# Will this change to a Trainium2 kernel pass its check?

The kernel runs 3 model parts in a row (bertl, olmo1, exaone) on the 8 cores of one Trainium2 chip. It is written with Tile and Bass and kept as a source tree under src/, which a build step joins into one file. The check builds it, runs it in the instruction-level simulator with the race detector on, and compares the outputs with a reference. The source before the change passes.

## The change

~~~diff
--- a/src/bertl/config.py
+++ b/src/bertl/config.py
@@ -5,4 +5,5 @@
 GROUPS = (("A", A), ("B", B))
 VECTORS = ("b_o", "b_down", "g_a", "b_a", "g_m", "b_m")
 SPREAD = VECTORS[2:]
+CHUNKS = {"A": ("A0", "A1"), "B": ("B0",)}
 
--- a/src/bertl/ffn.py
+++ b/src/bertl/ffn.py
@@ -1,21 +1,25 @@
-from src.bertl.config import A, B
+from src.bertl.config import A, B, CHUNKS
 from src.common.base import ACT, P
 from src.common.order import end
 def up(k, name):
     nc, t, g = k.nc, k.t, A if name == "A" else B
     made, done = k.pe[0], k.ac[0]
-    xg, hid, n = t[f"b_xg{name}"], t[f"b_hid{name}"], 8 * g.tok
+    hid, n, blocks = t[f"b_hid{name}"], 8 * g.tok, g.width // P
+    tiles = [[(q * blocks + b, f"b_xg{chunk}", (b % 2) * P + q * g.tok) for b in range(2 * i, 2 * i + 2) for q in range(g.parts)] for i, chunk in enumerate(CHUNKS[name])]
+    order = [(j, x) for x in tiles[0] for j in range(4)] if len(tiles) > 1 else []
+    order += [(j, x) for j in range(4) for x in tiles[-1]]
+    left = [8] * 4
     with k.section(f"b_up{name}") as ends:
-        for j in range(4):
-            bank = k.bank[j]
-            for kt in range(8):
-                q, b = divmod(kt, g.width // P)
-                at = b * P + q * g.tok
-                ins = nc.tensor.matmul(bank[:, 0:n], t["b_wup"][:, kt, j::4], xg[:, :, at : at + g.tok], start=kt == 0, stop=kt == 7)
-            made.up(ins)
-            nc.scalar.wait_ge(made.sem, j + 1)
-            done.up(nc.scalar.activation(hid[:, j, :], bank[:, 0:n], ACT.Gelu_apprx_tanh, bias=t["b_bup"][:, j : j + 1], scale=1.0))
-        end(ends, made, xg, t["b_wup"])
+        for i, (j, (kt, xg, at)) in enumerate(order):
+            ins = nc.tensor.matmul(k.bank[j][:, 0:n], t["b_wup"][:, kt, j::4], t[xg][:, :, at : at + g.tok], start=left[j] == 8, stop=left[j] == 1)
+            left[j] -= 1
+            if name == "A" and not i:
+                k.pe[1].up(ins)
+            if not left[j]:
+                made.up(ins)
+                nc.scalar.wait_ge(made.sem, j + 1)
+                done.up(nc.scalar.activation(hid[:, j, :], k.bank[j][:, 0:n], ACT.Gelu_apprx_tanh, bias=t["b_bup"][:, j : j + 1], scale=1.0))
+        end(ends, made, *(t[f"b_xg{chunk}"] for chunk in CHUNKS[name]), t["b_wup"])
         end(ends, done, hid, t["b_bup"], *k.bank[0:4])
 def down(k, name):
     nc, t, g = k.nc, k.t, A if name == "A" else B
--- a/src/bertl/out.py
+++ b/src/bertl/out.py
@@ -1,4 +1,4 @@
-from src.bertl.config import EPS, GROUPS, VECTORS
+from src.bertl.config import CHUNKS, EPS, GROUPS, VECTORS
 from src.common import rows, vectors
 from src.common.order import end
 BANKS = {"A": (0, 1, 2), "B": (3, 4, 5)}
@@ -33,8 +33,11 @@
         rowz = bank[:, 0 : g.width]
         mean, rstd = rows.stats(k, rowz, g, tmp[:], sbank, EPS)
         rows.apply(k, x1[:], rowz, mean, rstd, t[f"b_g_a{name}"][:], t[f"b_b_a{name}"][:], z[:])
-        rows.flip(k, t[f"b_x1t{name}"][:], x1[:], fbank, g.width)
-        end(ends, ve, z, x1, tmp, t[f"b_x1t{name}"], bank, sbank, fbank, t[f"b_g_a{name}"], t[f"b_b_a{name}"], t["eps5"])
+        outs = [t[f"b_x1t{n}"] for n in CHUNKS[name]]
+        rows.flip(k, outs, x1[:], fbank, g.width)
+        for i, out in enumerate(reversed(outs)):
+            end(ends, ve, out, at=ve.n - i)
+        end(ends, ve, z, x1, tmp, bank, sbank, fbank, t[f"b_g_a{name}"], t[f"b_b_a{name}"], t["eps5"])
         end(ends, pe, t["ident"], t[g.mean])
         end(ends, k.po[2], t["half"])
 
--- a/src/bertl/plan.py
+++ b/src/bertl/plan.py
@@ -25,13 +25,13 @@
         size = g.width * 2
         rows += [
             (f"b_z{n}", (195 if a else 197) * KB, (P, g.width), F32, "b_out", "b_close"),
-            (f"b_xg{n}", (51 if a else 59) * KB, (P, 8, g.width), BF, "b_out", "b_down"),
             (f"b_hid{n}", (63 if a else 67) * KB, (P, 4, 8 * g.tok), BF, "b_up", "b_down"),
             (f"b_x1{n}", 93 * KB + (0 if a else 1024), (P, g.width), BF, "b_out", "b_close"),
-            (f"b_x1t{n}", 94 * KB + (512 if a else 1536), (P, g.width), BF, "b_out", "b_up"),
             (f"b_st{n}", 98 * KB + (0 if a else 64), (P, 12), F32, "b_out", "b_close"),
             (f"b_y0{n}", 204 * KB + (0 if a else 1024), (P, g.width), BF, "b_close", "o_out"),
         ]
+    for i, n in enumerate(("A0", "A1", "B0")):
+        rows += [(f"b_x1t{n}", 94 * KB + 512 * (i + 1), (P, 256), BF, "b_out", "b_up"), (f"b_xg{n}", (51 + 4 * i) * KB, (P, 8, 256), BF, "b_out", "b_down")]
     for i, (n, g) in enumerate(GROUPS):
         rows += [(f"b_yp{n}", (69 + 8 * i) * KB, (P, 8, 8 * g.tok), BF, "b_down", "b_close")]
         rows += [(f"b_yg{n}", (81 + 8 * i) * KB, (P, 8, 8 * g.tok), BF, "b_down", "b_close")]
--- a/src/common/rows.py
+++ b/src/common/rows.py
@@ -35,14 +35,15 @@
         ve.up(nc.vector.tensor_scalar(out, scratch, rstd, None, ALU.mult))
     else:
         ve.up(nc.vector.scalar_tensor_tensor(out, scratch, rstd, bias, ALU.mult, ALU.add))
-def flip(k, out, src, bank, width):
+def flip(k, outs, src, bank, width):
     nc, t, ve, pe = k.nc, k.t, k.ve[3], k.pe[3]
-    n = width // 128
+    n = width // 128 // len(outs)
     to = bank[:].bitcast(src.dtype)
-    nc.tensor.wait_ge(ve.sem, ve.n)
-    for b in range(n):
-        ins = nc.tensor.transpose(to[:, b * 128 : b * 128 + 128], src[:, b * 128 : b * 128 + 128], t["ident"][:])
-    pe.up(ins)
-    nc.vector.wait_ge(pe.sem, pe.n)
-    ve.up(nc.vector.tensor_copy(out, to[:, 0 : n * 128]))
+    after(nc.tensor, ve)
+    for i, out in enumerate(outs):
+        for b in range(i * n, i * n + n):
+            ins = nc.tensor.transpose(to[:, b * 128 : b * 128 + 128], src[:, b * 128 : b * 128 + 128], t["ident"][:])
+        pe.up(ins)
+        after(nc.vector, pe)
+        ve.up(nc.vector.tensor_copy(out[:], to[:, i * n * 128 : (i + 1) * n * 128]))
 
--- a/src/exaone/attend.py
+++ b/src/exaone/attend.py
@@ -23,6 +23,8 @@
     best, total, new, inv = (sm[:, i : i + 1] for i in range(4))
     both, last = [k.bank[6], k.bank[7]], k.bank[4]
     with k.section("e_scores") as ends:
+        ac.up(nc.scalar.activation(t["junk"][:], t["half"][:], ACT.Exp))
+        end(ends, ac, t["junk"], t["half"])
         for b in range(B):
             for par in range(2):
                 e = slice(par * 64, par * 64 + 64)
--- a/src/olmo1/enter.py
+++ b/src/olmo1/enter.py
@@ -10,8 +10,9 @@
         mean, rstd = rows.stats(k, y[:], ENTRY, t["o_st0"][:], k.bank[2], EPS)
         after(nc.vector, k.po[2])
         ve.up(nc.vector.tensor_scalar(n0[:], y[:], mean, rstd, ALU.subtract, ALU.mult))
-        rows.flip(k, t["o_nt"][:], n0[:], k.bank[5], 512)
-        end(ends, ve, y, n0, t["o_nt"], t["o_st0"], k.bank[2], k.bank[5], t["eps6"])
+        rows.flip(k, [t["o_nt0"], t["o_nt1"]], n0[:], k.bank[5], 512)
+        end(ends, ve, t["o_nt0"], at=ve.n - 1)
+        end(ends, ve, y, n0, t["o_nt1"], t["o_st0"], k.bank[2], k.bank[5], t["eps6"])
         end(ends, pe, t["ident"], t["mean2"])
         end(ends, k.po[2], t["half"])
 def residual(k):
--- a/src/olmo1/ffn.py
+++ b/src/olmo1/ffn.py
@@ -1,31 +1,32 @@
 from src.common.base import ACT, ALU, P
 from src.common.order import after, end
+TILES = [[(4 * q + 2 * c + b, b * P + q * 32) for q in range(4) for b in range(2)] for c in range(2)]
+def step(k, name, n, j, bank, chunk, i):
+    kt, at = TILES[chunk][i]
+    w = k.t[f"o_w{n}{kt // 2}"][:, kt % 2, j * P : (j + 1) * P]
+    return k.nc.tensor.matmul(bank[:, 0:256], w, k.t[f"o_hg{name}{chunk}"][:, :, at : at + 32], start=not chunk and not i, stop=bool(chunk) and i == 7)
 def project(k, name, n, j, bank):
-    for kt in range(16):
-        q, b = divmod(kt, 4)
-        at = b * P + q * 32
-        ins = k.nc.tensor.matmul(bank[:, 0:256], k.t[f"o_w{n}{kt // 2}"][:, kt % 2, j * P : (j + 1) * P], k.t[f"o_hg{name}"][:, :, at : at + 32], start=kt == 0, stop=kt == 15)
+    for chunk in range(2):
+        for i in range(8):
+            ins = step(k, name, n, j, bank, chunk, i)
     return ins
-def several(k, name, n, blocks, banks, made):
-    first = None
-    for kt in range(16):
-        q, b = divmod(kt, 4)
-        at = b * P + q * 32
-        for j, bank in zip(blocks, banks):
-            ins = k.nc.tensor.matmul(bank[:, 0:256], k.t[f"o_w{n}{kt // 2}"][:, kt % 2, j * P : (j + 1) * P], k.t[f"o_hg{name}"][:, :, at : at + 32], start=kt == 0, stop=kt == 15)
-            first = first or ins
-            if kt == 15:
-                made.up(ins)
-    return first
 def gates_first(k, name):
     nc, t = k.nc, k.t
     made, acted, done = k.pe[0], k.ac[0], k.ve[0]
     with k.section(f"o_gates{name}") as ends:
-        k.pe[1].up(several(k, name, "g", range(4), k.bank[0:4], made))
+        for i in range(8):
+            for j in range(4):
+                ins = step(k, name, "g", j, k.bank[j], 0, i)
+                if not i and not j:
+                    k.pe[1].up(ins)
         for j in range(8):
             if j >= 4:
                 nc.tensor.wait_ge(acted.sem, j - 3)
                 made.up(project(k, name, "g", j, k.bank[j % 4]))
+            else:
+                for i in range(8):
+                    ins = step(k, name, "g", j, k.bank[j], 1, i)
+                made.up(ins)
             nc.scalar.wait_ge(made.sem, j + 1)
             acted.up(nc.scalar.activation(t["o_sgA"][:, j, :], k.bank[j % 4][:, 0:256], ACT.Silu))
         end(ends, made, *(t[f"o_wg{i}"] for i in range(8)))
@@ -35,13 +36,13 @@
             nc.vector.wait_ge(made.sem, j + 9)
             nc.vector.wait_ge(acted.sem, j + 1)
             done.up(nc.vector.tensor_tensor(t["o_hid"][:, j, :], k.bank[j % 4][:, 0:256], t["o_sgA"][:, j, :], ALU.mult))
-        end(ends, made, t[f"o_hg{name}"], *(t[f"o_wu{i}"] for i in range(8)))
+        end(ends, made, t[f"o_hg{name}0"], t[f"o_hg{name}1"], *(t[f"o_wu{i}"] for i in range(8)))
         end(ends, done, t["o_sgA"], t["o_hid"], *k.bank[0:4])
 def gate_up(k, name, lo, hi):
     nc, t = k.nc, k.t
     made = {"g": k.pe[0], "u": k.pe[1]}
     acted, done = k.ac[0], k.ve[0]
-    hg, hid, sg = t[f"o_hg{name}"], t["o_hid"], t["o_sg"]
+    hid, sg = t["o_hid"], t["o_sg"]
     with k.section(f"o_up{name}{lo}") as ends:
         used = set()
         for u in range(lo, hi):
@@ -62,7 +63,7 @@
                     after(nc.vector, acted)
                 done.up(nc.vector.tensor_tensor(hid[:, j, :], bank[:, 0:256], sg[:, j % 2, :], ALU.mult))
         last = made["gu"[(hi - 1) % 2]]
-        end(ends, last, hg)
+        end(ends, last, t[f"o_hg{name}0"], t[f"o_hg{name}1"])
         for n in {n for n, _ in used}:
             end(ends, made[n], *(t[f"o_w{n}{i}"] for i in range(8)))
             end(ends, acted if n == "g" else done, sg, *(k.bank[b] for m, b in used if m == n))
--- a/src/olmo1/loads.py
+++ b/src/olmo1/loads.py
@@ -12,11 +12,11 @@
 def output(k, lo, hi, gate=None):
     wo = k.ins["olmo1_w_o"]
     k.stream.feed(f"o_wo{lo}", [(k.t[f"o_wo{i}"], [(k.t[f"o_wo{i}"][:], wo[i * P : (i + 1) * P, :])]) for i in range(lo, hi)], gate=gate, piece=512)
-def hidden(k, n, lo, hi, gate=None, piece=2048):
+def hidden(k, n, which, gate=None, piece=2048):
     src = k.ins["olmo1_w_gate" if n == "g" else "olmo1_w_up"]
-    tiles = [k.t[f"o_w{n}{i}"] for i in range(lo, hi)]
-    parts = [[(x[:, j, :], src[(2 * i + j) * P : (2 * i + j + 1) * P, :]) for j in range(2)] for i, x in zip(range(lo, hi), tiles)]
-    k.stream.feed(f"o_w{n}{lo}", list(zip(tiles, parts)), gate=gate, piece=piece)
+    tiles = [k.t[f"o_w{n}{i}"] for i in which]
+    parts = [[(x[:, j, :], src[(2 * i + j) * P : (2 * i + j + 1) * P, :]) for j in range(2)] for i, x in zip(which, tiles)]
+    k.stream.feed(f"o_w{n}{which[0]}", list(zip(tiles, parts)), gate=gate, piece=piece)
 def gain(k):
     k.stream.feed("o_vec", [(k.t["o_vec"], [(k.t["o_vec"][:], k.ins["olmo1_g_m"][:].rearrange("(q c) -> q c", q=G.parts))])])
 def down(k, gate=None):
--- a/src/olmo1/out.py
+++ b/src/olmo1/out.py
@@ -30,8 +30,9 @@
         rows.apply(k, h2[:], bank[:], mean, rstd, t["o_gm"][:], None, t["o_u"][:])
         after(nc.scalar, ve)
         kept.up(nc.scalar.copy(x1[:], bank[:]))
-        rows.flip(k, t[f"o_ht{name}"][:], h2[:], fbank, 512)
-        end(ends, ve, h2, tmp, t[f"o_ht{name}"], sbank, fbank, t["o_u"], t["o_gm"], t["eps6"])
+        rows.flip(k, [t[f"o_ht{name}0"], t[f"o_ht{name}1"]], h2[:], fbank, 512)
+        end(ends, ve, t[f"o_ht{name}0"], at=ve.n - 1)
+        end(ends, ve, h2, tmp, t[f"o_ht{name}1"], sbank, fbank, t["o_u"], t["o_gm"], t["eps6"])
         end(ends, kept, x1, bank)
         end(ends, pe, t["ident"], t["mean4"])
         end(ends, k.po[2], t["half"])
--- a/src/olmo1/plan.py
+++ b/src/olmo1/plan.py
@@ -1,14 +1,14 @@
 from src.common.arena import KB
 from src.common.base import BF, F32, P
 def table():
-    raw = (("q", 111, "b_up", "b_close"), ("k", 139, "b_up", "b_close"), ("v", 131, "b_close", "o_enter"))
+    raw = (("q", 119, "b_up", "b_close"), ("k", 139, "b_up", "b_close"), ("v", 131, "b_close", "o_enter"))
     rows = [(f"o_raw{n}", at * KB, (P, 16, 256), BF, first, last) for n, at, first, last in raw]
     rows += [("o_wf", 163 * KB, (P, 8, 768), BF, "b_out", "o_qkv"), ("o_fold", 127 * KB, (P, 4, 256), F32, "b_out", "o_enter")]
     rows += [(f"o_cs{i}", (179 + i) * KB, (P, 4, P), BF, "start", "b_flip") for i in range(2)]
     rows += [("vecs", 181 * KB, (48, P), BF, "start", "b_flip"), ("cols", 205 * KB + 512, (P, 48), F32, "b_flip", "end")]
     rows += [("o_cst", 193 * KB, (P, 2, 512), BF, "b_flip", "o_qkv")]
-    rows += [("o_n0", 96 * KB, (P, 512), BF, "b_close", "o_enter"), ("o_nt", 97 * KB, (P, 512), BF, "b_close", "o_enter")]
-    rows += [("o_ng", 175 * KB, (P, 8, 512), BF, "o_enter", "o_qkv")]
+    rows += [("o_n0", 96 * KB, (P, 512), BF, "b_close", "o_enter"), *((f"o_nt{i}", 97 * KB + 512 * i, (P, 256), BF, "b_close", "o_enter") for i in range(2))]
+    rows += [(f"o_ng{i}", (175 + 4 * i) * KB, (P, 8, 256), BF, "o_enter", "o_qkv") for i in range(2)]
     rows += [("o_rope", 183 * KB, (P, 4, 512), BF, "o_qkv", "o_qkv")]
     rows += [(f"o_{n}{h}", (187 + 2 * h + i) * KB, (P, 512), BF, "o_qkv", "o_attend") for h in range(2) for i, n in enumerate("qk")]
     rows += [("o_v", 191 * KB, (P, 4, 256), BF, "o_qkv", "o_attend")]
@@ -17,7 +17,7 @@
     rows += [("o_mix", 198 * KB, (P, 8, 2, 64), BF, "o_attend", "o_out"), ("o_got", 200 * KB, (P, 8, 2, 64), BF, "o_attend", "o_out")]
     rows += [("o_sm", 205 * KB + 704, (P, 2, 4), F32, "o_attend", "o_attend"), ("o_inv", 205 * KB + 736, (P, 4, 2), BF, "o_attend", "o_attend")]
     rows += [("o_st0", 205 * KB + 768, (P, 12), F32, "b_close", "o_enter")]
-    rows += [(f"o_wo{i}", (99 + 4 * i) * KB, (P, 2048), BF, "b_close" if i < 3 else "o_qkv", "o_out") for i in range(16)]
+    rows += [(f"o_wo{i}", (99 + 4 * i) * KB, (P, 2048), BF, "b_up" if i < 4 else "b_close" if i < 5 else "o_qkv", "o_out") for i in range(16)]
     rows += [(f"o_wg{i}", (35 + 4 * i) * KB, (P, 2, 1024), BF, "o_qkv", "o_upB") for i in range(8)]
     rows += [(f"o_wu{i}", (67 + 4 * i) * KB, (P, 2, 1024), BF, "o_ffnA", "o_upB") for i in range(8)]
     rows += [(f"o_wd{j}", (99 + 4 * j) * KB, (P, 2048), BF, "o_ffnA", "o_downB") for j in range(8)]
@@ -30,8 +30,8 @@
             (f"o_yd{n}", (202 + i) * KB, (P, 512), BF, "o_enter", "o_out"),
             (f"o_x1{n}", (167 + 2 * i) * KB, (P, 512), F32, "o_out", "o_close" + n),
             (f"o_h2{n}", (171 + i) * KB, (P, 512), BF, "o_out", "o_out"),
-            (f"o_ht{n}", (173 + i) * KB, (P, 512), BF, "o_out", "o_ffnA"),
-            (f"o_hg{n}", (176 + 8 * i) * KB, (P, 8, 512), BF, "o_out", "o_ffnA" if n == "A" else "o_upB"),
+            *((f"o_ht{n}{c}", (173 + i) * KB + 512 * c, (P, 256), BF, "o_out", "o_ffnA") for c in range(2)),
+            *((f"o_hg{n}{c}", (176 + 8 * i + 4 * c) * KB, (P, 8, 256), BF, "o_out", "o_ffnA" if n == "A" else "o_upB") for c in range(2)),
             (f"o_st{n}", 205 * KB + 832 + 64 * i, (P, 12), F32, "o_out", "o_out"),
         ]
     rows += [("o_y1A", 164 * KB, (P, 512), BF, "o_closeA", "end"), ("o_allA", 51 * KB, (P, 8, 512), BF, "e_out", "end")]
--- a/src/olmo1/qkv.py
+++ b/src/olmo1/qkv.py
@@ -7,39 +7,43 @@
     made, swapped, valued, _ = k.pe
     raw, out_v = k.ac[0], k.ac[1]
     first, turned = k.ve[0], k.ve[1]
-    ng, wf, cst = t["o_ng"], t["o_wf"], t["o_cst"]
+    wf, cst = t["o_wf"], t["o_cst"]
     rope = t["o_rope"]
     qbank, sbank, vbank = [k.bank[i] for i in (0, 1, 4, 5)], [k.bank[i] for i in (6, 7)], [k.bank[i] for i in (2, 3)]
     with k.section("o_qkv") as ends:
-        def project(u):
+        def tiles(chunk):
+            return [(4 * q + 2 * chunk + b, b * 128 + q * 64) for b in range(2) for q in range(2)]
+        def project(u, chunk):
             h, n = TURNED[u]
             col = (0 if n == "q" else 256) + 128 * h
-            for kt in range(8):
-                q, b = divmod(kt, 4)
-                at = b * 128 + q * 64
-                ins = nc.tensor.matmul(qbank[u][:], wf[:, kt, col : col + 128], ng[:, :, at : at + 64], start=kt == 0, stop=kt == 7)
-            made.up(ins)
-        def values(i):
+            for i, (kt, at) in enumerate(tiles(chunk)):
+                ins = nc.tensor.matmul(qbank[u][:], wf[:, kt, col : col + 128], t[f"o_ng{chunk}"][:, :, at : at + 64], start=not chunk and not i, stop=bool(chunk) and i == 3)
+            return ins
+        def values(i, chunk):
             for r in range(4):
                 part = slice(r % 2 * 64, r % 2 * 64 + 64)
-                for kt in range(8):
-                    q, b = divmod(kt, 4)
-                    at = b * 128 + q * 64
-                    ins = nc.tensor.matmul(vbank[i][part, r // 2 * 256 : r // 2 * 256 + 256], ng[:, 4 * i + r, at : at + 64], wf[:, kt, 512:768], start=kt == 0, stop=kt == 7)
-            valued.up(ins)
+                for j, (kt, at) in enumerate(tiles(chunk)):
+                    first = not chunk and not j and r < 2
+                    ins = nc.tensor.matmul(vbank[i][part, r // 2 * 256 : r // 2 * 256 + 256], t[f"o_ng{chunk}"][:, 4 * i + r, at : at + 64], wf[:, kt, 512:768], start=first, stop=bool(chunk) and j == 3, skip_group_check=True)
+            return ins
         def swap(u):
             nc.tensor.wait_ge(raw.sem, u + 1)
             if u >= 2:
                 nc.tensor.wait_ge(turned.sem, u - 1)
             swapped.up(nc.tensor.matmul(sbank[u % 2][:], t["swap"][:], rope[:, u % 2, :], start=True, stop=True))
-        project(0)
-        project(1)
-        values(0)
+        k.pe[3].up(project(0, 0))
+        for u in range(1, 4):
+            project(u, 0)
+        for i in range(2):
+            values(i, 0)
+        made.up(project(0, 1))
+        made.up(project(1, 1))
+        valued.up(values(0, 1))
         swap(0)
         swap(1)
-        values(1)
-        project(2)
-        project(3)
+        valued.up(values(1, 1))
+        made.up(project(2, 1))
+        made.up(project(3, 1))
         swap(2)
         swap(3)
         k.ac[2].up(nc.scalar.activation(t["junk"][:], t["half"][:], ACT.Exp))
@@ -63,8 +67,7 @@
             k.ve[2].up(second)
             nc.vector.wait_ge(k.ve[2].sem, u + 1)
             turned.up(nc.vector.tensor_tensor(t[f"o_{n}{h}"][:], rope[:, 2, :], rope[:, 3, :], ALU.add))
-        end(ends, swapped, ng, wf, t["swap"])
-        end(ends, valued, ng, wf)
+        end(ends, swapped, t["o_ng0"], t["o_ng1"], wf, t["swap"])
         end(ends, raw, *qbank)
         end(ends, out_v, t["o_v"], *vbank)
         end(ends, turned, rope, cst, *sbank, *(t[f"o_{n}{h}"] for h, n in TURNED))
--- a/src/schedule.py
+++ b/src/schedule.py
@@ -1,6 +1,6 @@
 from src.bertl import attend as b_attend, close as b_close, ffn as b_ffn, flip as b_flip, loads as b_loads, out as b_out
 from src.bertl import plan as b_plan
-from src.bertl.config import GROUPS
+from src.bertl.config import CHUNKS, GROUPS
 from src.common import consts
 from src.common.base import BF
 from src.common.exchange import gather, meeting, scatter
@@ -36,14 +36,15 @@
         scatter(m, 0, t["b_got"][:], t["b_mix"][:])
     b_out.spread(k, ("g_a", "b_a"))
     b_out.project(k)
-    with meeting(k, [t["b_xgA"], t["b_xgB"]]) as m:
+    with meeting(k, [t[f"b_xg{c}"] for c in ("A0", "A1", "B0")]) as m:
         for i, (n, g) in enumerate(GROUPS):
             b_out.norm(k, n, g)
-            gather(m, i, t[f"b_xg{n}"][:], t[f"b_x1t{n}"][:])
+            for j, c in enumerate(CHUNKS[n]):
+                gather(m, 2 * i + j, t[f"b_xg{c}"][:], t[f"b_x1t{c}"][:])
     b_out.spread(k, ("g_m", "b_m"))
     bridge(k, 7, 16)
-    o_loads.projections(k, "qk", gate=(k.pe[0], 1))
-    e_loads.past(k, "k")
+    o_loads.projections(k, "qk", gate=(k.pe[1], 1))
+    o_loads.output(k, 0, 4)
     b_ffn.up(k, "A")
     with meeting(k, [t["b_ygA"], t["b_ygB"]]) as m:
         for i, n in enumerate("AB"):
@@ -53,11 +54,12 @@
             scatter(m, i, t[f"b_yg{n}"][:], t[f"b_yp{n}"][:])
             o_fold.run(k, "qk"[i])
     o_loads.projections(k, "v", gate=(k.pe[1], 1))
-    o_loads.output(k, 0, 3)
+    o_loads.output(k, 4, 5)
     b_close.run(k, "A")
-    with meeting(k, [t["o_ng"]]) as m:
+    with meeting(k, [t["o_ng0"], t["o_ng1"]]) as m:
         o_enter.run(k)
-        gather(m, 0, t["o_ng"][:], t["o_nt"][:])
+        for c in range(2):
+            gather(m, c, t[f"o_ng{c}"][:], t[f"o_nt{c}"][:])
     b_close.run(k, "B")
     o_enter.residual(k)
     o_fold.run(k, "v")
@@ -65,8 +67,8 @@
 def olmo1(k):
     t = k.t
     o_loads.gain(k)
-    o_loads.output(k, 3, 16, gate=(k.pe[0], 1))
-    o_loads.hidden(k, "g", 0, 4, piece=512)
+    o_loads.output(k, 5, 16, gate=(k.pe[3], 1))
+    o_loads.hidden(k, "g", (0, 2, 4, 6), piece=512)
     o_qkv.run(k)
     y0 = {n: k.nc.dram_tensor(f"y0{n}", [8, 128, g.width], BF) for n, g in GROUPS}
     with meeting(k, list(y0.values()), "first0") as m:
@@ -77,15 +79,17 @@
         scatter(m, 0, t["o_got"][:].rearrange("p r h c -> p r (h c)"), t["o_mix"][:].rearrange("p s h c -> p s (h c)"))
     o_out.spread(k)
     bridge(k, 7, 12)
+    e_loads.past(k, "k", gate=(k.pe[1], 1))
     o_out.project(k)
-    with meeting(k, [t["o_hgA"], t["o_hgB"]]) as m:
+    with meeting(k, [t[f"o_hg{n}{c}"] for n in "AB" for c in range(2)]) as m:
         for i, n in enumerate("AB"):
             o_out.norm(k, n)
-            gather(m, i, t[f"o_hg{n}"][:], t[f"o_ht{n}"][:])
+            for c in range(2):
+                gather(m, 2 * i + c, t[f"o_hg{n}{c}"][:], t[f"o_ht{n}{c}"][:])
     e_keys.run(k)
     bridge(k, 5, 6)
-    o_loads.hidden(k, "g", 4, 8, gate=(k.pe[1], 1))
-    o_loads.hidden(k, "u", 0, 8)
+    o_loads.hidden(k, "g", (1, 3, 5, 7), gate=(k.pe[1], 1))
+    o_loads.hidden(k, "u", range(8))
     o_loads.down(k)
     e_loads.queries(k)
     o_ffn.gates_first(k, "A")
@@ -101,11 +105,10 @@
         k.stores.put(k.outs[0][at : at + g.tok, col], own[part, :])
         rest = k.outs[0][at + g.tok : at + 8 * g.tok, col].rearrange("(r i) c -> r i c", i=g.tok)
         k.stores.put(rest, others[1:8, part, :])
-def send_rows(k, half=None):
+def send_rows(k, m, i, half=None):
     name, part = ("o_allA", slice(0, 128)) if half is None else (f"o_allB{half}", slice(64 * half, 64 * half + 64))
     to, src = k.t[name], o_close.target(k, "A" if half is None else "B", half)
-    with meeting(k, [to], "first_" + name) as m:
-        to_first(k, m, 0, to[:], lambda r: [(to[part, r, :], src[part, :])])
+    to_first(k, m, i, to[:], lambda r: [(to[part, r, :], src[part, :])])
 def store_rows(k, name, quarters):
     for q in quarters:
         part = slice(32 * q, 32 * q + 32)
@@ -118,7 +121,7 @@
 def group_b(k):
     t = k.t
     e_loads.small(k)
-    o_ffn.gate_up(k, "B", 0, 2)
+    o_ffn.gate_up(k, "B", 0, 4)
     o_close.run(k, "A", 0)
     o_close.run(k, "A", 1)
     with meeting(k, [t["e_xg"]], "e") as m:
@@ -126,48 +129,49 @@
         gather(m, 0, t["e_xg"][:], t["e_xs"][:])
     e_loads.past(k, "v", gate=(k.pe[0], 1))
     e_loads.tiles(k, "e_wo", "exaone_w_o")
-    o_ffn.gate_up(k, "B", 2, 5)
+    o_ffn.gate_up(k, "B", 4, 7)
     e_qkv.run(k)
-    o_ffn.gate_up(k, "B", 5, 8)
+    o_ffn.gate_up(k, "B", 7, 10)
     e_attend.turn(k)
-    o_ffn.gate_up(k, "B", 8, 9)
     e_attend.scores(k)
     e_loads.tiles(k, "e_wg", "exaone_w_gate")
     e_loads.up(k, 0, 3)
-    o_ffn.gate_up(k, "B", 9, 12)
+    o_ffn.gate_up(k, "B", 10, 14)
     e_attend.flip(k)
     e_attend.mix(k)
     e_loads.up(k, 3, 4)
-    o_ffn.gate_up(k, "B", 12, 13)
     with meeting(k, [t["e_parts0"]], "e") as m:
         e_out.partial(k, "a", "e_wo", 2, "e_mT")
         gather(m, 0, t["e_parts0"][:], t["e_part"][:])
-    o_ffn.gate_up(k, "B", 13, 16)
-    send_rows(k)
+    o_ffn.gate_up(k, "B", 14, 16)
+    with meeting(k, [t["o_allA"]], "first_A") as m:
+        send_rows(k, m, 0)
     e_loads.tiles(k, "e_wd", "exaone_w_down", gate=(k.pe[3], 1))
     store_rows(k, "A", range(4))
-    e_out.total(k, "a", "e_parts0")
-    o_ffn.down(k, "B", 0, 2)
-    e_out.add_norm(k, "a", 16)
     with meeting(k, [t["o_yg0"]]) as m:
-        o_ffn.down(k, "B", 2, 6)
-        e_ffn.run(k)
-        o_ffn.down(k, "B", 6, 8)
+        o_ffn.down(k, "B", 0, 3)
+        e_out.total(k, "a", "e_parts0")
+        o_ffn.down(k, "B", 3, 5)
+        e_out.add_norm(k, "a", 16)
+        o_ffn.down(k, "B", 5, 8)
         scatter(m, 0, t["o_yg0"][:], t["o_yp0"][:])
+    e_ffn.run(k)
+    o_ffn.down(k, "B", 8, 10)
     with meeting(k, [t["e_parts1"]], "e") as m:
         e_out.partial(k, "m", "e_wd", 4, "e_hid")
         gather(m, 0, t["e_parts1"][:], t["e_part"][:])
     with meeting(k, [t["o_yg1"]]) as m:
-        o_ffn.down(k, "B", 8, 12)
+        o_ffn.down(k, "B", 10, 14)
         o_close.run(k, "B", 0)
-        o_ffn.down(k, "B", 12, 16)
+        o_ffn.down(k, "B", 14, 16)
         scatter(m, 0, t["o_yg1"][:], t["o_yp1"][:])
-    send_rows(k, 0)
-    store_rows(k, "B", (0, 1))
-    e_out.total(k, "m", "e_parts1")
-    e_out.add_norm(k, "m", 32)
-    o_close.run(k, "B", 1)
-    send_rows(k, 1)
+    with meeting(k, [t["o_allB0"], t["o_allB1"]], "first_B") as m:
+        send_rows(k, m, 0, 0)
+        store_rows(k, "B", (0, 1))
+        e_out.total(k, "m", "e_parts1")
+        e_out.add_norm(k, "m", 32)
+        o_close.run(k, "B", 1)
+        send_rows(k, m, 1, 1)
     e_close.run(k)
     k.stores.put(k.outs[2][:, :], t["e_row"][:].rearrange("i h p c -> i (h p c)"))
     store_rows(k, "B", (2, 3))
~~~

## Review

The change splits gathered tiles into chunks, moves weight loads and merges meetings. What does the short helper exchange.py, on whose meeting, gather and scatter the change leans, say about meetings?

~~~text
$ grep -rnE . src/common/exchange.py
1:from contextlib import contextmanager
2:from src.common.base import GROUP
3:@contextmanager
4:def meeting(k, recvs, stream=None):
5:    with k.tc.collective(replica_groups=GROUP, shared_outs=[r[:] for r in recvs], sems=len(recvs), stream=stream) as cc:
6:        yield cc
7:def scatter(cc, i, recv, send):
8:    n = cc.remote_dma_broadcast_einops(recv, send, remote_sem=cc.sems[i], rearrange="R p S f -> S p R f")
9:    cc.wait_inc(cc.sems[i], n, acquire=[recv])
10:def gather(cc, i, recv, send):
11:    n = cc.remote_dma_broadcast_einops(recv, send, remote_sem=cc.sems[i], repeat="R p f -> S p R f")
12:    cc.wait_inc(cc.sems[i], n, acquire=[recv])
13:def gather_dram(cc, i, recv, send):
14:    n = cc.remote_dma_broadcast_einops(recv, send, remote_sem=cc.sems[i], repeat="R p f -> S R p f")
15:    cc.wait_inc(cc.sems[i], n, acquire=[recv])
~~~

exchange.py showed that meetings make one semaphore per receive tile. What does order.py do in end, with its argument at, and in after, on which the split tiles of the change rest for their release points?

~~~text
$ grep -rnE . src/common/order.py
1:from contextlib import contextmanager
2:class Count:
3:    def __init__(self, tc, name):
4:        self.sem, self.n, self.past = tc.alloc_semaphore(name), 0, 0
5:    def up(self, ins, by=1):
6:        ins.then_inc(self.sem, by)
7:        self.n += by
8:        return self.n
9:class Kit:
10:    def __init__(self, tc, ins, outs):
11:        self.tc, self.nc, self.ins, self.outs = tc, tc.nc, ins, outs
12:        for name, n in (("pe", 4), ("ac", 4), ("ve", 5), ("po", 3)):
13:            setattr(self, name, [Count(tc, f"{name}{i}") for i in range(n)])
14:        self.counts = [*self.pe, *self.ac, *self.ve, *self.po]
15:        self.t = {}
16:    @contextmanager
17:    def section(self, name):
18:        for c in self.counts:
19:            c.past, c.n = c.past + c.n, 0
20:        ends, done = [], {}
21:        with self.tc.tile_critical(name=name, done=done):
22:            yield ends
23:            for c in self.counts:
24:                if c.n:
25:                    done[c.sem, c.n] = []
26:            for c, n, tensors in ends:
27:                done.setdefault((c.sem, n), []).extend(x[:] for x in tensors)
28:def end(ends, count, *tensors, at=None):
29:    ends.append((count, count.n if at is None else at, tensors))
30:def after(engine, count):
31:    engine.wait_ge(count.sem, count.n)
~~~

order.py showed that section counts restart at 0 and that end releases at a count. Which sections and loads stand around each changed gate in src/schedule.py?

~~~text
$ cat -n src/schedule.py | sed -n '1,80p'
1	from src.bertl import attend as b_attend, close as b_close, ffn as b_ffn, flip as b_flip, loads as b_loads, out as b_out
2	from src.bertl import plan as b_plan
3	from src.bertl.config import GROUPS
4	from src.common import consts
5	from src.common.base import BF
6	from src.common.exchange import gather, meeting, scatter
7	from src.common.first import Stores, to_first
8	from src.common.warm import bridge
9	from src.exaone import attend as e_attend, close as e_close, ffn as e_ffn, keys as e_keys, loads as e_loads, out as e_out
10	from src.exaone import plan as e_plan, qkv as e_qkv
11	from src.olmo1 import attend as o_attend, close as o_close, enter as o_enter, ffn as o_ffn, fold as o_fold, loads as o_loads, out as o_out
12	from src.olmo1 import plan as o_plan, qkv as o_qkv, tables as o_tables
13	LIFE = ["start", "b_flip", "b_qkv", "b_attend", "b_out", "b_up", "b_down", "b_close", "o_enter", "o_qkv", "o_attend", "o_out", "e_keys"]
14	LIFE += ["o_ffnA", "o_closeA", "e_qkv", "e_attend", "e_flip", "e_mix", "o_upB", "e_out", "e_norm", "e_ffn", "o_downB", "o_closeB", "e_close", "end"]
15	def place(k, arena):
16	    for table in (consts.table("start", "end"), b_plan.table(), o_plan.table(), e_plan.table()):
17	        arena.place(table, LIFE)
18	def run(k):
19	    k.stores = Stores(k)
20	    bertl(k)
21	    olmo1(k)
22	    group_b(k)
23	def bertl(k):
24	    t = k.t
25	    b_loads.first(k)
26	    consts.make(k.nc, t)
27	    b_loads.vectors(k)
28	    o_loads.first(k)
29	    b_loads.second(k, gate=(k.pe[2], 2))
30	    bridge(k, 7, 14)
31	    b_flip.run(k)
32	    b_attend.run(k)
33	    o_tables.run(k)
34	    bridge(k, 7, 10)
35	    with meeting(k, [t["b_got"]]) as m:
36	        scatter(m, 0, t["b_got"][:], t["b_mix"][:])
37	    b_out.spread(k, ("g_a", "b_a"))
38	    b_out.project(k)
39	    with meeting(k, [t["b_xgA"], t["b_xgB"]]) as m:
40	        for i, (n, g) in enumerate(GROUPS):
41	            b_out.norm(k, n, g)
42	            gather(m, i, t[f"b_xg{n}"][:], t[f"b_x1t{n}"][:])
43	    b_out.spread(k, ("g_m", "b_m"))
44	    bridge(k, 7, 16)
45	    o_loads.projections(k, "qk", gate=(k.pe[0], 1))
46	    e_loads.past(k, "k")
47	    b_ffn.up(k, "A")
48	    with meeting(k, [t["b_ygA"], t["b_ygB"]]) as m:
49	        for i, n in enumerate("AB"):
50	            if i:
51	                b_ffn.up(k, n)
52	            b_ffn.down(k, n)
53	            scatter(m, i, t[f"b_yg{n}"][:], t[f"b_yp{n}"][:])
54	            o_fold.run(k, "qk"[i])
55	    o_loads.projections(k, "v", gate=(k.pe[1], 1))
56	    o_loads.output(k, 0, 3)
57	    b_close.run(k, "A")
58	    with meeting(k, [t["o_ng"]]) as m:
59	        o_enter.run(k)
60	        gather(m, 0, t["o_ng"][:], t["o_nt"][:])
61	    b_close.run(k, "B")
62	    o_enter.residual(k)
63	    o_fold.run(k, "v")
64	    bridge(k, 7, 16)
65	def olmo1(k):
66	    t = k.t
67	    o_loads.gain(k)
68	    o_loads.output(k, 3, 16, gate=(k.pe[0], 1))
69	    o_loads.hidden(k, "g", 0, 4, piece=512)
70	    o_qkv.run(k)
71	    y0 = {n: k.nc.dram_tensor(f"y0{n}", [8, 128, g.width], BF) for n, g in GROUPS}
72	    with meeting(k, list(y0.values()), "first0") as m:
73	        for i, n in enumerate("AB"):
74	            to_first(k, m, i, y0[n][:, :, :], lambda r: [(y0[n][r, :, :], t[f"b_y0{n}"][:])])
75	    o_attend.run(k)
76	    with meeting(k, [t["o_got"]]) as m:
77	        scatter(m, 0, t["o_got"][:].rearrange("p r h c -> p r (h c)"), t["o_mix"][:].rearrange("p s h c -> p s (h c)"))
78	    o_out.spread(k)
79	    bridge(k, 7, 12)
80	    o_out.project(k)
~~~

schedule.py lines 45, 55 and 68 showed gated loads and the sections that follow them; the LIFE list gives the order of lifetimes. What does arena.py check when it places a table, that is, does it refuse two tiles that share bytes during one phase, or only place them?

~~~text
$ grep -rnE . src/common/arena.py
1:from src.common.base import BF, F32, P
2:KB = 1024
3:SIZE = 207 * KB
4:class Arena:
5:    def __init__(self, k, stack):
6:        self.k, nc = k, k.nc
7:        stack.enter_context(nc.sbuf_tensor("arena", [P, SIZE // 4], F32))
8:        self.base, self.placed = nc.sbuf_base - SIZE, []
9:        k.bank = [nc.alloc_psum_tensor(f"bank{i}", [P, 512], F32) for i in range(8)]
10:    def place(self, table, life):
11:        for name, at, shape, dtype, first, last in table:
12:            size = (2 if dtype == BF else 4) * _product(shape[1:])
13:            a, b = life.index(first), life.index(last)
14:            assert at % 32 == 0 and at + size <= SIZE and a <= b, name
15:            for other, lo, hi, c, d in self.placed:
16:                assert at >= hi or at + size <= lo or a > d or b < c, f"{name} meets {other}"
17:            self.placed.append((name, at, at + size, a, b))
18:            self.k.t[name] = self.k.nc.alloc_sbuf_tensor_at(name, list(shape), dtype, offset=self.base + at)
19:def _product(shape):
20:    n = 1
21:    for s in shape:
22:        n *= s
23:    return n
~~~

arena.py line 16 asserts that no two placed tiles share bytes while their phases overlap, so a wrong move such as the earlier phase of o_wo0 to o_wo3 or the shift of o_rawq to 119 KB would stop the build. Which bytes and phases does src/bertl/plan.py hold?

~~~text
$ cat -n src/bertl/plan.py | sed -n '1,38p'
1	from src.bertl.config import GROUPS, SPREAD
2	from src.common.arena import KB
3	from src.common.base import BF, F32, P
4	def table():
5	    rows = [(f"b_x{i}", (99 + 2 * i) * KB, (P, 1024), BF, "start", "b_flip") for i in range(6)]
6	    rows += [(f"b_xt{b}", (111 + 6 * b) * KB, (P, 8, 384), BF, "b_flip", "b_attend") for b in range(2)]
7	    rows += [(f"b_w{n}", (123 + 2 * i) * KB, (P, 8, P), BF, "start", "b_attend") for i, n in enumerate("qkv")]
8	    for b in range(2):
9	        rows += [(f"b_{n}t{b}", 129 * KB + 768 * (2 * i + b), (P, 384), BF, "b_qkv", "b_attend") for i, n in enumerate("qk")]
10	        rows += [(f"b_v{b}", 132 * KB + 768 * b, (P, 3, P), BF, "b_qkv", "b_attend")]
11	        rows += [(f"b_r{b}", 145 * KB + 512 + 768 * b, (P, 384), BF, "b_attend", "b_attend")]
12	        rows += [(f"b_pT{b}", 136 * KB + 512 + 4608 * b, (P, 2, 3, 384), BF, "b_attend", "b_attend")]
13	    rows += [("b_p", 133 * KB + 512, (P, 2, 2, 384), BF, "b_attend", "b_attend"), ("b_sm", 192 * KB + 512, (P, 2, 4), F32, "b_attend", "b_attend"), ("b_inv", 192 * KB + 544, (P, 6, 2), BF, "b_attend", "b_attend")]
14	    rows += [(f"b_wo{i}", (147 + 4 * i) * KB, (P, 2, 1024), BF, "start", "b_out") for i in range(4)]
15	    for i, n in enumerate(SPREAD):
16	        rows += [(f"b_{n}A", (183 + i) * KB, (P, 512), BF, "b_attend", "b_close"), (f"b_{n}B", 187 * KB + 512 * i, (P, 256), BF, "b_attend", "b_close")]
17	    rows += [("b_vecA", 3 * KB, (2, 6, 512), BF, "start", "b_close"), ("b_vecB", 9 * KB, (4, 6, 256), BF, "start", "b_close")]
18	    rows += [("b_xo", 189 * KB, (96, 1024), BF, "start", "b_out")]
19	    rows += [(f"b_b{n}", 192 * KB + 32 * i, (P, 4 if n == "up" else 1), F32, "start", "b_down") for i, n in enumerate(("q", "k", "up"))]
20	    rows += [("b_bv", 192 * KB + 256, (P, P), BF, "start", "b_attend")]
21	    rows += [("b_mix", 199 * KB + 512, (P, 8, 96), BF, "b_attend", "b_out"), ("b_got", 201 * KB, (P, 8, 96), BF, "b_attend", "b_out")]
22	    rows += [("b_wup", 35 * KB, (P, 8, 512), BF, "start", "b_down"), ("b_wdn", 43 * KB, (P, 4, 1024), BF, "start", "b_down")]
23	    for n, g in GROUPS:
24	        a = n == "A"
25	        size = g.width * 2
26	        rows += [
27	            (f"b_z{n}", (195 if a else 197) * KB, (P, g.width), F32, "b_out", "b_close"),
28	            (f"b_xg{n}", (51 if a else 59) * KB, (P, 8, g.width), BF, "b_out", "b_down"),
29	            (f"b_hid{n}", (63 if a else 67) * KB, (P, 4, 8 * g.tok), BF, "b_up", "b_down"),
30	            (f"b_x1{n}", 93 * KB + (0 if a else 1024), (P, g.width), BF, "b_out", "b_close"),
31	            (f"b_x1t{n}", 94 * KB + (512 if a else 1536), (P, g.width), BF, "b_out", "b_up"),
32	            (f"b_st{n}", 98 * KB + (0 if a else 64), (P, 12), F32, "b_out", "b_close"),
33	            (f"b_y0{n}", 204 * KB + (0 if a else 1024), (P, g.width), BF, "b_close", "o_out"),
34	        ]
35	    for i, (n, g) in enumerate(GROUPS):
36	        rows += [(f"b_yp{n}", (69 + 8 * i) * KB, (P, 8, 8 * g.tok), BF, "b_down", "b_close")]
37	        rows += [(f"b_yg{n}", (81 + 8 * i) * KB, (P, 8, 8 * g.tok), BF, "b_down", "b_close")]
38	    return rows
~~~

The plan shows what the moved rows meet: o_wo0 to o_wo3 at 99 to 115 KB meet b_x and b_xt, which end in b_flip and b_attend, and o_rawq at 119 KB meets b_xt1, b_wq and b_wk, which end in b_attend. Bank use, the qkv start flags and the meetings are still open. Now o_qkv keeps groups open across start flags, and flip transposes beside a copy in one bank. What do the documents say about start and its reach within a bank?

~~~text
$ grep -rnE 'zero.?region|pending|start=True|skip_group_check|accumulation group|start flag' docs
(library or docs, not printed)
~~~

docs/trainium-docs/memories/02-psum.md lines 14, 124 to 135 and 156 to 173 say that start clears bits over one bank times the 32-row quadrants written, data untouched, and that the group check can be skipped. In o_qkv rows 0:64 and 64:128 thus start apart. Next, for the merged meetings: which lines of the pages in docs name shared_outs, tc.collective, stream= or wait_inc?

~~~text
$ grep -rnE 'shared_outs|tc\.collective|stream=|wait_inc' docs
(library or docs, not printed)
~~~

The grep pointed, among others, to docs/trainium-docs/programming-models/02-tile.md lines 87, 114, 120, 328 and 329. What do lines 133 to 165 say about a section with done: where do its instructions wait?

~~~text
$ cat -n docs/trainium-docs/programming-models/02-tile.md | sed -n '133,168p'
(library or docs, not printed)
~~~

02-tile.md lines 153 to 160 say that each body instruction waits for earlier work on its own tensors, that a body's own waits are raised by what a listed semaphore held at entry, and that an increment waits for the previous section's count. Does src/common/rows.py import after, and which counts and banks does stats use ahead of the new two-step flip?

~~~text
$ cat -n src/common/rows.py | sed -n '1,47p'
1	from dataclasses import dataclass
2	from src.common.base import ALU
3	from src.common.order import after
4	@dataclass(frozen=True)
5	class Group:
6	    tok: int
7	    parts: int
8	    width: int
9	    @property
10	    def mean(self):
11	        return f"mean{self.parts}"
12	def stats(k, z, g, tmp, bank, eps):
13	    nc, t, ve, pe, po = k.nc, k.t, k.ve[3], k.pe[3], k.po[2]
14	    st, mv, m, r = tmp[:, 0:6], tmp[:, 6:8], tmp[:, 8:10], tmp[:, 10:11]
15	    ve.up(nc.vector.bn_stats(st, z))
16	    after(nc.vector, ve)
17	    ve.up(nc.vector.bn_aggr(mv, st))
18	    after(nc.vector, ve)
19	    ve.up(nc.vector.scalar_tensor_tensor(mv[:, 1:2], mv[:, 0:1], mv[:, 0:1], mv[:, 1:2], ALU.mult, ALU.add))
20	    after(nc.tensor, ve)
21	    pe.up(nc.tensor.matmul(bank[:, 0:2], t[g.mean][:], mv, start=True, stop=True))
22	    after(nc.vector, pe)
23	    ve.up(nc.vector.tensor_tensor(m, bank[:, 0:2], t[eps][:], ALU.add))
24	    after(nc.vector, ve)
25	    ve.up(nc.vector.scalar_tensor_tensor(r, m[:, 0:1], m[:, 0:1], m[:, 1:2], ALU.mult, ALU.subtract, reverse1=True))
26	    after(nc.gpsimd, ve)
27	    po.up(nc.gpsimd.tensor_tensor(r, r, t["half"][:], ALU.pow))
28	    return m[:, 0:1], r
29	def apply(k, out, z, mean, rstd, gain, bias, scratch):
30	    nc, ve = k.nc, k.ve[3]
31	    ve.up(nc.vector.scalar_tensor_tensor(scratch, z, mean, gain, ALU.subtract, ALU.mult))
32	    after(nc.vector, ve)
33	    after(nc.vector, k.po[2])
34	    if bias is None:
35	        ve.up(nc.vector.tensor_scalar(out, scratch, rstd, None, ALU.mult))
36	    else:
37	        ve.up(nc.vector.scalar_tensor_tensor(out, scratch, rstd, bias, ALU.mult, ALU.add))
38	def flip(k, out, src, bank, width):
39	    nc, t, ve, pe = k.nc, k.t, k.ve[3], k.pe[3]
40	    n = width // 128
41	    to = bank[:].bitcast(src.dtype)
42	    nc.tensor.wait_ge(ve.sem, ve.n)
43	    for b in range(n):
44	        ins = nc.tensor.transpose(to[:, b * 128 : b * 128 + 128], src[:, b * 128 : b * 128 + 128], t["ident"][:])
45	    pe.up(ins)
46	    nc.vector.wait_ge(pe.sem, pe.n)
47	    ve.up(nc.vector.tensor_copy(out, to[:, 0 : n * 128]))
~~~

rows.py line 3 imports after, and lines 15 to 37 count with up and wait with after, so the two-step flip follows in count. In that flip a transpose of the second half may write a bank while the copy reads its first half: nothing makes the second transposes wait for the first copy. What do lines 156 to 200 of 02-psum.md say about this, and about how the group check treats skipped groups?

~~~text
$ cat -n docs/trainium-docs/memories/02-psum.md | sed -n '156,204p'
(library or docs, not printed)
~~~

Lines 156 to 173 and 187 to 189 answer that the bits are safe in o_qkv where vbank takes one start on each of rows 0:64 and 64:128 and its other groups use other columns, skipped groups open none, and different engines that access one bank and quadrant at the same time collide on the chip even on disjoint columns. Which lines in lib/concourse make the simulator's race detector see such a bank collision?

~~~text
$ grep -rnE '[Bb]ank.?[Cc]ollision|PSUM_COLLISION|psum_collision|same_bank|[Bb]ank.{0,30}quadrant.{0,60}(race|collid|order)|psum_bank.{0,30}race' lib/concourse
(library or docs, not printed)
~~~

The grep pointed to one place, line 48 of lib/concourse/race_detector.pyi. Does the text around it count accesses of two engines to one bank and quadrant as a race, even on disjoint columns?

~~~text
$ cat -n lib/concourse/race_detector.pyi | sed -n '20,80p'
(library or docs, not printed)
~~~

Lines 44 to 49 of race_detector.pyi answer that two engines on one bank and quadrant with nothing ordering them are a race, whatever bytes they touch, which fits the new flip. The flip hazard should fire on the lines read; the number of semaphore slots stays open. Does the run report a PSUM bank conflict in rows.flip?

## Verdict

1. The change splits the gathered tiles, moves loads and merges sends. rows.flip now works in one chunk per out.
2. Memory: in bertl's plan, o_wo0 to o_wo3 and o_rawq at 119 KB meet b_x, b_xt, b_wq and b_wk, which have ended; arena.py line 16 would refuse an overlap. consts was not read.
3. o_qkv: start falls on rows 0:64 and 64:128, separate quadrants, and the other columns overwrite cleared bits (02-psum.md lines 156 to 169).
4. Meetings make one semaphore per receive tile (exchange.py line 5); first_B uses semaphores 0 and 1 in its own stream. Slot numbers stay open.
5. Weightiest: old flip, rows.py lines 42 to 47, finished all transposes before its one copy. The new flip calls after(nc.tensor, ve) once, ahead of the loop. For two outs, TensorE goes on to the second transposes while VectorE copies the first out from the same bank; no semaphore orders them. race_detector.pyi lines 44 to 49 count this as PsumBankConflict even on disjoint bytes. b_normA likely meets it first.

Forecast: data race.

## The check

~~~text
tile_stack_bertl_olmo1_exaone.py: 41 modules, 1628 lines
E   concourse.bass_interp.WorkerRaceCondition: Worker process crashed during simulation: 1 (exit code 1), 2 (exit code 1), 3 (exit code 1), 4 (exit code 1), 5 (exit code 1), 6 (exit code 1), 7 (exit code 1), 8 (exit code 1)
E   Worker 1 raised bass_rust.PsumBankConflict: PSUM bank conflict (core 0): DVE READ(bank2) and the earlier PE WRITE(bank2) both use PSUM bank 2, partitions 0-31, and nothing orders them: the earlier instruction is PE instruction #300 and engine DVE is only synchronized with PE instructions through #298. Two engines may not access one 2048-byte PSUM bank within the same 32-partition quadrant at the same time, reads included and whether or not their bytes overlap (here partitions 0-127 on PE and 0-127 on DVE): the bank is one single-ported RAM per partition and the hardware does not arbitrate. On trn2 the NEFF runs to completion and NRT reports TRAINIUM_NC_ERROR_TYPE_PSUM_COLLISION (NRT_EXEC_COMPLETED_WITH_ERR, code 1004), a colliding read can return corrupted data and a colliding Activation or DVE write is mostly dropped; measured for every pairing of a PE write, an Activation read or write and a DVE read or write in one block, clean across quadrants and across banks. Order the two with a semaphore wait, or put them on different banks. (neuron-cc's scheduler fences such pairs, in a 
E   Prior Instruction I-991 :  PE Matmult out=[dt.bfloat16@bank2_set+384:[[1024, 128], [1, 128]]] in=[dt.bfloat16@timed_kernel/ident_94_set:[[128, 128], [1, 128]], dt.bfloat16@timed_kernel/b_x1A_158_set+384:[[512, 128], [1, 128]]] start_tensor_calc=True stop_tensor_calc=True is_transpose=True tile_size=(128, 128) tile_position=(0, 0)  update:S[pe3]++1 layer=timed_kernel
E   Current Instruction I-989 : DVE TensorCopy wait:S[pe3]>=4 out=[dt.bfloat16@timed_kernel/b_x1tA0_166_set:[[256, 128], [1, 256]]] in=[dt.bfloat16@bank2_set:[[1024, 128], [1, 256]]]  update:S[ve3]++1 layer=timed_kernel
E   Prior WRITE AP: PhysicalAccessPattern(ap=[[1024, 128], [1, 128]], offset=384, dtype=dt.bfloat16, dynamic_ap_info=None, memref='bank2', memsetref='bank2_set', shape_register=None, bass_ap=None)
E   Current READ AP: PhysicalAccessPattern(ap=[[1024, 128], [1, 256]], offset=0, dtype=dt.bfloat16, dynamic_ap_info=None, memref='bank2', memsetref='bank2_set', shape_register=None, bass_ap=None)
E   Prior Instruction Traceback:
E     File "test_sim_stack_bertl_olmo1_exaone.py", line 1161, in test_tile_stack_bertl_olmo1_exaone
E       _rtest()
E     File "test_sim_stack_bertl_olmo1_exaone.py", line 867, in test_tile_stack_bertl_olmo1_exaone
E       _ret = tile_stack_bertl_olmo1_exaone_kernel(tc, ins, outs)
E     File "src/main.py:22, in tile_stack_bertl_olmo1_exaone_kernel
E       schedule__run(k)
E     File "src/schedule.py:20, in schedule__run
E       schedule__bertl(k)
E     File "src/schedule.py:41, in schedule__bertl
E       bertl_out__norm(k, n, g)
E     File "src/bertl/out.py:37, in bertl_out__norm
E       common_rows__flip(k, outs, x1[:], fbank, g.width)
E     File "src/common/rows.py:45, in common_rows__flip
E       ins = nc.tensor.transpose(to[:, b * 128 : b * 128 + 128], src[:, b * 128 : b * 128 + 128], t["ident"][:])
E   Current Instruction Traceback:
E     File "test_sim_stack_bertl_olmo1_exaone.py", line 1161, in test_tile_stack_bertl_olmo1_exaone
E       _rtest()
E     File "test_sim_stack_bertl_olmo1_exaone.py", line 867, in test_tile_stack_bertl_olmo1_exaone
E       _ret = tile_stack_bertl_olmo1_exaone_kernel(tc, ins, outs)
E     File "src/main.py:22, in tile_stack_bertl_olmo1_exaone_kernel
E       schedule__run(k)
E     File "src/schedule.py:20, in schedule__run
E       schedule__bertl(k)
E     File "src/schedule.py:41, in schedule__bertl
E       bertl_out__norm(k, n, g)
E     File "src/bertl/out.py:37, in bertl_out__norm
E       common_rows__flip(k, outs, x1[:], fbank, g.width)
E     File "src/common/rows.py:48, in common_rows__flip
E       ve.up(nc.vector.tensor_copy(out[:], to[:, i * n * 128 : (i + 1) * n * 128]))
E   (The other workers' errors are in this exception's `raised`, and on stderr.)
1 failed
~~~

## Finding the cause

The run reports PsumBankConflict on bank2 between the transpose of rows.py line 45 and the copy of line 48 in b_normA, as traced. This patch moves the wait of TensorE for VectorE into the loop of flip. Does any other conflict remain once each chunk's transposes wait for the copy before them?

The message names a DVE TensorCopy that reads columns 0 to 255 of bank2 into b_x1tA0 after waiting for pe3 >= 4, and a PE transpose that writes bank2 from element offset 384 on and raises pe3 as well. Both come from rows.flip, lines 45 and 48, called by src/bertl/out.py line 37. The first pair of transposes raises pe3 to 4, which lets the copy go; TensorE goes straight on to the second pair, since the change put after(nc.tensor, ve) ahead of the loop over outs, where it covers src and no copy. Before the change one copy followed all transposes. One bank and the same quadrants are thus used by two engines with nothing ordering them, which the race detector refuses even on disjoint columns.

~~~diff
--- a/src/common/rows.py
+++ b/src/common/rows.py
@@ -39,8 +39,8 @@
     nc, t, ve, pe = k.nc, k.t, k.ve[3], k.pe[3]
     n = width // 128 // len(outs)
     to = bank[:].bitcast(src.dtype)
-    after(nc.tensor, ve)
     for i, out in enumerate(outs):
+        after(nc.tensor, ve)
         for b in range(i * n, i * n + n):
             ins = nc.tensor.transpose(to[:, b * 128 : b * 128 + 128], src[:, b * 128 : b * 128 + 128], t["ident"][:])
         pe.up(ins)
~~~

The second pair of transposes now waits until ve has counted the first copy, so bank2 and the banks of the other callers of flip change hands in order. The first chunk still goes out early. The check likely passes; slot numbers of the meetings remain the least certain part.

~~~text
tile_stack_bertl_olmo1_exaone.py: 41 modules, 1628 lines
Relative error of output 0 in the simulator: 3.507e-03
Relative error of output 1 in the simulator: 6.203e-03
Relative error of output 2 in the simulator: 9.223e-03
1 passed
~~~

The fix was run again with one part left out at a time (lines of the changed kernel):
- src/common/rows.py:42: not needed, the check passes without it.
- src/common/rows.py:44: needed, the last part left.

What is left of the fix, which passes:

~~~diff
--- a/src/common/rows.py
+++ b/src/common/rows.py
@@ -41,6 +41,7 @@
     to = bank[:].bitcast(src.dtype)
     after(nc.tensor, ve)
     for i, out in enumerate(outs):
+        after(nc.tensor, ve)
         for b in range(i * n, i * n + n):
             ins = nc.tensor.transpose(to[:, b * 128 : b * 128 + 128], src[:, b * 128 : b * 128 + 128], t["ident"][:])
         pe.up(ins)
~~~

## Why

In src/common/rows.py the changed flip makes one copy per out, but calls after(nc.tensor, ve) once, ahead of the loop. In b_out.norm the first two transposes let the copy into b_x1tA0 go at pe3 >= 4, while TensorE went on to write the second pair into the same bank2, with no wait for that copy. The run stopped with PsumBankConflict: the DVE read of columns 0 to 255 was ordered behind PE only through #298, and #300 wrote from column 384. With the wait inside the loop the check passed, with or without the one ahead of it. In these runs flip failed where a copy was unordered against later transposes of the same call into its bank, and held where semaphore waits ordered every copy with all transposes of that call.

Read before the verdict: src/schedule.py:1-80, src/bertl/plan.py:1-38, docs/trainium-docs/programming-models/02-tile.md:133-168, src/common/rows.py:1-47, docs/trainium-docs/memories/02-psum.md:156-204, lib/concourse/race_detector.pyi:20-80.
